# Will this change to a Trainium2 kernel pass its check?

The kernel runs 3 model parts in a row (gemma270, modernb, openelm) on the 8 cores of one Trainium2 chip. It is written with Tile and Bass and kept as a source tree under src/, which a build step joins into one file. The check builds it, runs it in the instruction-level simulator with the race detector on, and compares the outputs with a reference. The source before the change passes.

## The change

~~~diff
--- a/src/common/acttable.py
+++ b/src/common/acttable.py
@@ -20,6 +20,10 @@
         if self.used:
             after(self.core, section, *self.used)
         self.load, self.used = section, [section]
+    def switch(self, func):
+        if SETS[func.name] != self.set:
+            self.set = SETS[func.name]
+            self.core.nc.scalar.preload_act_table_set(self.set)
     def __call__(self, out, in_, func, **kw):
         self.want(func.name)
         done = self.core.nc.scalar.activation(out, in_, func, **kw)
--- a/src/common/gated.py
+++ b/src/common/gated.py
@@ -1,4 +1,4 @@
-from src.common.hw import ALU, BF16, F32, P
+from src.common.hw import ALU, BANK_F32, BF16, F32, P
 from src.common.pipe import Pipe
 LAG = 2
 class Step:
@@ -8,31 +8,38 @@
         sizes = [m for _, m in self.tiles]
         cuts = [i for i in range(len(sizes)) if i == 0 or sizes[i] != sizes[i - 1]] + [len(sizes)]
         return [(slice(a, b), sizes[a]) for a, b in zip(cuts, cuts[1:])]
+def places(pipe, banks):
+    return [(pipe.bank(b, [BANK_F32]), 0, b) for b in banks]
 class Gated:
-    def __init__(self, pipe, steps, n, banks, hid, func, source, out, r=None):
+    def __init__(self, pipe, steps, n, ring, hid, func, source, out, r=None):
         core = pipe.core
-        self.pipe, self.nc, self.steps, self.banks, self.hid, self.func = pipe, core.nc, steps, banks, hid, func
+        self.pipe, self.nc, self.steps, self.ring, self.hid, self.func = pipe, core.nc, steps, ring, hid, func
         self.source, self.out_bank, self.r, self.n = source, out[1], r, n
         most = max(len(s.tiles) for s in steps)
-        ring = [pipe.bank(b, [most * 2 * n]) for b in banks]
         pipe.adopt(out[0], [out[1]])
-        self.views = [[self.view(ring[t % len(ring)], len(s.tiles), j) for j in range(2)] for t, s in enumerate(steps)]
+        self.views = [[self.view(t, len(s.tiles), j) for j in range(2)] for t, s in enumerate(steps)]
         self.acts = [core.tmp("act", [P, most, n], BF16) for _ in range(2)]
         self.gates = [core.tmp("gate", [P, most, n], F32) for _ in range(2)] if r is not None else []
-    def view(self, bank, k, j):
-        return bank[:, 0 : k * 2 * self.n].rearrange("p (f j n) -> p f j n", f=k, j=2)[:, :, j, :]
+        self.projected = [set() for _ in steps]
+    def view(self, t, k, j):
+        tile, at, _ = self.ring[t % len(self.ring)]
+        return tile[:, at : at + k * 2 * self.n].rearrange("p (f j n) -> p f j n", f=k, j=2)[:, :, j, :]
     def bank(self, t):
-        return self.banks[t % len(self.banks)]
-    def project(self, t):
+        return self.ring[t % len(self.ring)][2]
+    def project(self, t, tiles=None):
         s, pe = self.steps[t], self.nc.tensor
+        tiles = [f for f in (range(len(s.tiles)) if tiles is None else tiles) if f not in self.projected[t]]
+        self.projected[t].update(tiles)
         def emit():
-            for f, (_, m) in enumerate(s.tiles):
+            for f in tiles:
+                m = s.tiles[f][1]
                 for j in range(2):
                     pairs = s.projections[f][j]
                     for i, (lhsT, rhs) in enumerate(pairs):
                         mm = pe.matmul(self.views[t][j][0:m, f, :], lhsT, rhs, start=i == 0, stop=i == len(pairs) - 1)
             return mm
-        self.pipe.pe(emit, reads=[self.source, *s.weights], banks=[self.bank(t)])
+        if tiles:
+            self.pipe.pe(emit, reads=[self.source, *s.weights], banks=[self.bank(t)])
     def scale(self, t):
         if self.r is not None:
             k = len(self.steps[t].tiles)
@@ -79,9 +86,9 @@
                     guests.pop(0)()
         for guest in guests:
             guest()
-def feed_forward(core, name, *args, behind=(), **how):
+def feed_forward(core, name, steps, n, banks, *args, behind=(), **how):
     pipe = Pipe(core, name)
-    gated = Gated(pipe, *args, **how)
+    gated = Gated(pipe, steps, n, places(pipe, banks), *args, **how)
     with pipe.section(gated.func, behind):
         gated.run()
     return pipe.anchors
--- a/src/gemma270/ffn.py
+++ b/src/gemma270/ffn.py
@@ -1,21 +1,26 @@
-from src.common.gated import Gated, Step
+from src.common.gated import Gated, Step, places
 from src.common.hw import ACT
 from src.common.matmul import cols
 from src.common.pipe import Pipe
 from src.gemma270.config import DIM_TILES, G_M2, HIDDEN_BANKS, HIDDEN_TILES
 from src.gemma270.project import Residual, add_normed, output_bank
 class Ffn:
-    def __init__(self, core, i, g, behind=(), guests=None):
+    def __init__(self, core, i, g):
         self.core, self.i, self.g = core, i, g
         self.bank, self.acc, self.sums = output_bank(core, g)
-        s, step = f"g{i}.", g.hidden_step
-        h, hid, r = (core.tile(s + t + g.tag) for t in ("h2", "hid", "r2"))
-        steps = [self.step(range(t, t + step), h, hid) for t in range(0, HIDDEN_TILES, step)]
-        pipe = Pipe(core, f"{s}ffn{g.tag}")
-        gated = Gated(pipe, steps, g.size, HIDDEN_BANKS, hid, ACT.Gelu_apprx_tanh, h, (self.bank, g.out_bank), r)
-        with pipe.section(gated.func, behind):
+        self.end = None
+    def gated(self, pipe, ring):
+        g, s = self.g, f"g{self.i}."
+        h, hid, r = (self.core.tile(s + t + g.tag) for t in ("h2", "hid", "r2"))
+        steps = [self.step(range(t, t + g.hidden_step), h, hid) for t in range(0, HIDDEN_TILES, g.hidden_step)]
+        return Gated(pipe, steps, g.size, ring, hid, ACT.Gelu_apprx_tanh, h, (self.bank, g.out_bank), r)
+    def section(self, guests=None):
+        pipe = Pipe(self.core, f"g{self.i}.ffn{self.g.tag}")
+        gated = self.gated(pipe, places(pipe, HIDDEN_BANKS))
+        with pipe.section(gated.func):
             gated.run(guests(pipe) if guests else ())
         self.end = pipe.anchors
+        return self
     def step(self, tiles, h, hid):
         c, s, w = tiles[0] // 4, f"g{self.i}.", self.core.stream
         gate, up, down = (w[f"{s}w_{kind}{c}"] for kind in ("gate", "up", "down"))
--- /dev/null
+++ b/src/gemma270/last.py
@@ -0,0 +1,59 @@
+from src.common.arena import view
+from src.common.hw import ACT, ALU, P
+from src.common.pipe import Pipe
+from src.gemma270.config import A, B, DIM_TILES, G_M2, GROUPS
+N = 32
+SUM_BANK = 1
+def odd(t):
+    return t[..., 0:64].rearrange("p k (i s) -> p k i s", s=2)[..., 1] if len(t.shape) == 3 else t[:, 0:64].rearrange("p (i s) -> p i s", s=2)[..., 1]
+class Last:
+    def __init__(self, core):
+        self.core, self.nc = core, core.nc
+        self.sq, self.z, self.old, self.log, self.r = (core.tile("g.last_" + t) for t in ("sq", "z", "old", "log", "r"))
+        self.ones, self.gains = core.tile("ones"), core.tile("gains")
+    def cut(self, t, g):
+        at = N * GROUPS.index(g)
+        return t[..., at : at + N]
+    def gather(self, g):
+        self.nc.gpsimd.tensor_copy(self.cut(self.old[:], g), odd(self.core.tile("g.x" + g.tag)[:]))
+    def steps(self, pipe, ffn, sums):
+        g, nc = ffn.g, self.nc
+        y, bank = odd(ffn.acc), g.out_bank
+        pipe.adopt(ffn.bank, [bank])
+        eps = self.core.tile(f"g{ffn.i}.eps2{g.tag}")
+        gain = self.core.gain_block(G_M2 + 5 * ffn.i, DIM_TILES, N)
+        sq, z, log = (self.cut(t[:], g) for t in (self.sq, self.z, self.log))
+        def add_up():
+            for k in range(DIM_TILES):
+                done = nc.tensor.matmul(sums[0], self.ones[:], sq[:, k, :], start=k == 0, stop=k == DIM_TILES - 1)
+            return done
+        return [
+            lambda: pipe.act(lambda: nc.scalar.activation(sq, y, ACT.Square), writes=[(self.sq, g.tag)], banks=[bank]),
+            lambda: pipe.pe(add_up, reads=[(self.sq, g.tag), self.ones], banks=[sums[1]]),
+            lambda: pipe.dve(lambda: nc.vector.tensor_tensor(log, sums[0], odd(eps[:]), ALU.add), reads=[eps], writes=[(self.log, g.tag)], banks=[sums[1]]),
+            lambda: pipe.dve(lambda: nc.vector.tensor_tensor(z, y, gain, ALU.mult), reads=[self.gains], writes=[(self.z, g.tag)], banks=[bank]),
+        ]
+    def guests(self, ffn):
+        sums = ffn.bank[:, DIM_TILES * A.size : DIM_TILES * A.size + N], A.out_bank
+        return lambda pipe: self.steps(pipe, ffn, sums)
+    def section(self, ffn):
+        pipe = Pipe(self.core, "g1.last")
+        tile = pipe.bank(SUM_BANK, [512])
+        square, add_up, take, scale = self.steps(pipe, ffn, (tile[:, 0:N], SUM_BANK))
+        act, v, out = self.nc.scalar, self.nc.vector, self.core.tile("m.x")
+        shape = [P, DIM_TILES, 2 * N]
+        with pipe.section(ACT.Exp):
+            square()
+            pipe.fill(tile, SUM_BANK, 1)
+            add_up()
+            take(), scale()
+            pipe.act(lambda: act.activation(self.log[:], self.log[:], ACT.Ln), reads=[self.log], writes=[self.log])
+            pipe.act(lambda: act.activation(self.r[:], self.log[:], ACT.Exp, scale=-0.5), reads=[self.log], writes=[self.r])
+            pipe.fill(tile, SUM_BANK, 4)
+            spread = self.r[:].unsqueeze(1).to_broadcast(shape)
+            pipe.dve(lambda: v.tensor_tensor(self.z[:], self.z[:], spread, ALU.mult), reads=[self.z, self.r], writes=[self.z])
+            for step, to, tiles in ((0, slice(0, 5), slice(0, 5)), (1, slice(5, 6), slice(0, 1))):
+                emit = lambda: v.tensor_tensor(out[:, to], self.old[:, tiles], self.z[:, tiles], ALU.add)
+                pipe.dve(emit, reads=[self.old, self.z], writes=[(out, step)])
+        return pipe.anchors
+
--- a/src/gemma270/plan.py
+++ b/src/gemma270/plan.py
@@ -2,21 +2,27 @@
 from src.common.hw import BF16, F32, I32
 from src.common.stream import rows_of
 from src.gemma270.config import A, DIM_TILES, GROUPS, HIDDEN_TILES, LAYERS, TOKENS
-STAGES = ["g0.front", "g0.first", "g0.attendB", "g0.ffnA", "g0.behindA", "g0.ffnB", "g1.behindB", "g1.ffnA", "g1.behindA", "g1.ffnB", "g1.postB"]
+STAGES = ["g0.front", "g0.first", "g0.attendB", "g0.ffnA", "g0.behindA", "g0.ffnB", "g1.behindB", "g1.behindA", "g1.ffnB", "g1.postB"]
 ATTEND = [("g0.first", "g0.attendB"), ("g1.behindB", "g1.behindA")]
 HOME = [("g0.first", "g0.behindA"), ("g1.behindB", "g1.behindA")]
 MADE = [("g0.front", "g0.front"), ("g0.behindA", "g1.behindB")]
+FFN = [("g0.ffnA", "g0.ffnB"), ("g1.behindA", "g1.ffnB")]
 NEXT = dict(zip(STAGES, STAGES[1:]))
 def buffers():
     n = TOKENS
     b = [
         Buf("g.x_rows", [2, 640], BF16, "load", "g0.front", parts=80),
         Buf("g.turn_rows", [2, 2, 128], BF16, "load", "g0.front", parts=80),
-        Buf("g.cos", [n], F32, "load", "g1.ffnA"),
-        Buf("g.sin", [n], F32, "load", "g1.ffnA"),
+        Buf("g.cos", [n], F32, "load", "g1.behindA"),
+        Buf("g.sin", [n], F32, "load", "g1.behindA"),
         Buf("g.key_pos", [256], I32, "load", "g0.front"),
         Buf("g.mask", [256], BF16, "load", "g1.behindA"),
         Buf("g.go", [1], F32, "load", "end"),
+        Buf("g.last_sq", [DIM_TILES, 64], BF16, "g1.ffnB", "g1.postB"),
+        Buf("g.last_z", [DIM_TILES, 64], F32, "g1.ffnB", "g1.postB"),
+        Buf("g.last_old", [DIM_TILES, 64], F32, "g1.ffnB", "g1.postB"),
+        Buf("g.last_log", [64], F32, "g1.ffnB", "g1.postB"),
+        Buf("g.last_r", [64], F32, "g1.ffnB", "g1.postB"),
         *(Buf(f"g.work_{x}Q", [512], F32, "g0.front", "g0.first") for x in "ab"),
     ]
     for g in GROUPS:
@@ -27,7 +33,7 @@
     for i in range(LAYERS):
         for k, g in enumerate(GROUPS):
             s, t, m = f"g{i}.", g.tag, g.size
-            made, att, home, ffn = MADE[i][k], ATTEND[i][k], HOME[i][k], s + "ffn" + t
+            made, att, home, ffn = MADE[i][k], ATTEND[i][k], HOME[i][k], FFN[i][k]
             b += [
                 Buf(s + "h" + t, [DIM_TILES, m], BF16, made, made),
                 Buf(s + "k" + t, [2, m], BF16, made, home),
@@ -40,7 +46,7 @@
                 Buf(s + "mix" + t, [2, 4, m], BF16, att, home),
                 Buf(s + "h2" + t, [DIM_TILES, m], BF16, home, ffn),
                 Buf(s + "r2" + t, [m], F32, home, ffn),
-                Buf(s + "eps2" + t, [m], F32, home, NEXT[ffn]),
+                Buf(s + "eps2" + t, [m], F32, home, "m.qkv" if i else NEXT[ffn]),
                 Buf(s + "hid" + t, [HIDDEN_TILES, m], BF16, ffn, NEXT[ffn]),
             ]
     return b
--- a/src/gemma270/project.py
+++ b/src/gemma270/project.py
@@ -59,27 +59,6 @@
         self.scaled(self.z)
     def add(self):
         self.pipe.dve(lambda: self.nc.vector.tensor_tensor(self.x[:], self.x[:], self.z[:], ALU.add), reads=[self.x, self.z], writes=[self.x])
-class Last(Residual):
-    def __init__(self, pipe, ffn, sums):
-        core, n, g = pipe.core, 32, ffn.g
-        odd = lambda t: t[..., 0:64].rearrange("p k (i s) -> p k i s", s=2)[..., 1] if len(t.shape) == 3 else t[:, 0:64].rearrange("p (i s) -> p i s", s=2)[:, :, 1]
-        shape = [P, DIM_TILES, n]
-        tiles = core.tmp("sq", shape, BF16), core.tmp("work_a", shape, F32), core.tmp("rstd_ln", [P, n], F32), core.tmp("rstd", [P, n], F32)
-        eps2 = core.tile(f"g{ffn.i}.eps2{g.tag}")
-        super().__init__(pipe, g, (odd(ffn.acc), g.out_bank), sums, G_M2 + 5 * ffn.i, eps2, tiles)
-        self.shape, self.n, self.old, self.eps2_odd = shape, n, odd(self.x[:]), odd(eps2[:])
-        self.sum_view = sums[0][:, sums[1] : sums[1] + n]
-        self.out = core.tile("m.x")
-    def scale(self):
-        gain = self.core.gain_block(self.first_gain, DIM_TILES, self.n)
-        self.pipe.dve(lambda: self.nc.vector.tensor_tensor(self.z[:], self.y, gain, ALU.mult), reads=[self.gains], writes=[self.z], banks=[self.bank])
-    def take(self):
-        emit = lambda: self.nc.vector.tensor_tensor(self.log[:], self.sum_view, self.eps2_odd, ALU.add)
-        self.pipe.dve(emit, reads=[self.plus], writes=[self.log], banks=[self.sum_bank])
-    def add(self):
-        for step, out, tiles in ((0, slice(0, 5), slice(0, 5)), (1, slice(5, 6), slice(0, 1))):
-            emit = lambda: self.nc.vector.tensor_tensor(self.out[:, out, 32:64], self.old[:, tiles], self.z[:, tiles, :], ALU.add)
-            self.pipe.dve(emit, reads=[self.x, self.z], writes=[(self.out, ("B", step))])
 class Output(Residual):
     def __init__(self, pipe, i, g, y, sums, tiles):
         view_of = view(y[0], DIM_TILES, g.size, start=y[1])
--- a/src/gemma270/stretches.py
+++ b/src/gemma270/stretches.py
@@ -2,7 +2,7 @@
 from src.common.pipe import Pipe
 from src.gemma270.attend import BANK_KEYS, Attention
 from src.gemma270.config import A, B, DIM_TILES
-from src.gemma270.project import Last, Output, norm_tiles
+from src.gemma270.project import Output, norm_tiles
 from src.gemma270.qkv import KeysValues, Queries
 def finish(out, before=lambda: None, between=lambda: None):
     out.square()
@@ -185,37 +185,25 @@
         kv.value()
         q.square(pipe, 0)
     return pipe.anchors, q
-def behind_a(core, i, ffn):
-    pipe = Pipe(core, f"g{i}.behindA")
+def turn_queries(core, q):
+    pipe = Pipe(core, "g1.turnB")
+    q.adopt(pipe)
+    with pipe.section():
+        for part in range(len(q.places)):
+            for step in q.turn(pipe, part):
+                step()
+def behind_a(core, ffn):
+    pipe = Pipe(core, "g1.behindA")
     wide, two = pipe.bank(0, [3 * BANK_KEYS]), pipe.bank(4, [2 * BANK_KEYS])
-    att = WideAttention(pipe, i, wide, two, ffn.bank)
-    res = ffn.residual(pipe, (two, 768, 5), norm_tiles(core, A.size))
-    out = Output(pipe, i, B, (wide, 1024, 2), (two, 800, 5), norm_tiles(core, B.size))
-    with pipe.section(ACT.Exp):
-        res.square()
-        att.run(
-            scores=lambda: (res.scale(), res.add_up()),
-            top=res.take,
-            scores3=lambda: pipe.fill(ffn.bank, 3, 3),
-            top3=res.rstd,
-            normalize3=lambda: (res.norm(), res.add()),
-        )
+    gated = ffn.gated(pipe, [(wide, 0, 0), (wide, 512, 1), (two, 0, 4)])
+    att = WideAttention(pipe, 1, wide, two, ffn.bank)
+    out = Output(pipe, 1, B, (wide, 1024, 2), (two, 800, 5), norm_tiles(core, B.size))
+    with pipe.section(ACT.Exp):
+        att.run(scores3=lambda: pipe.fill(ffn.bank, 3, 3))
         out.project()
-        finish(out, lambda: pipe.fill(two, 4, 2), lambda: pipe.fill(two, 4, 10))
-    return pipe.anchors
-def last(core, ffn):
-    pipe = Pipe(core, "g1.last")
-    sums = pipe.bank(1, [BANK_KEYS])
-    pipe.adopt(ffn.bank, [B.out_bank])
-    res = Last(pipe, ffn, (sums, 0, 1))
-    with pipe.section(ACT.Exp):
-        res.square()
-        pipe.fill(sums, 1, 1)
-        res.add_up()
-        res.scale()
-        res.take()
-        res.rstd()
-        pipe.fill(sums, 1, 4)
-        res.norm(), res.add()
-    return pipe.anchors
+        rest = lambda: (gated.project(0), gated.project(1), gated.project(2, range(2)))
+        finish(out, lambda: gated.project(0, range(2)), rest)
+        core.act.switch(gated.func)
+        gated.run()
+    ffn.end = pipe.anchors
 
--- a/src/modernb/plan.py
+++ b/src/modernb/plan.py
@@ -12,7 +12,7 @@
         Buf("m.key_pos", [512], I32, "late", "late"),
         Buf("m.gap", [512], F32, "late", "late"),
         Buf("m.mask", [512], BF16, "late", "m.att"),
-        Buf("m.x", [DIM_TILES, n], BF16, "g1.behindA", "m.att"),
+        Buf("m.x", [DIM_TILES, n], BF16, "g1.postB", "m.att"),
         Buf("m.x1", [DIM_TILES, n], F32, "m.att", "m.ffn"),
         Buf("m.xb", [DIM_TILES, n], BF16, "m.att", "m.att"),
         Buf("m.h", [DIM_TILES, n], BF16, "m.qkv", "m.qkv"),
--- a/src/modernb/qkv.py
+++ b/src/modernb/qkv.py
@@ -8,11 +8,6 @@
 PART = [P, HALF, TOKENS]
 def exchange(core):
     return Exchange(core, [core.tile("m.keys"), core.tile("m.vals")], 2)
-def take(core, engine):
-    src = core.tile("g.xA")[:].rearrange("p k (i s) -> p k i s", s=2)[:, :, :, 1]
-    dst = core.tile("m.x")[:, :, 0:32]
-    engine.tensor_copy(dst[:, 0:5, :], src)
-    engine.tensor_copy(dst[:, 5, :], src[:, 0, :])
 class Turned:
     def __init__(self, pipe, weight, scale, plain, rotated):
         core = pipe.core
--- a/src/schedule.py
+++ b/src/schedule.py
@@ -7,6 +7,7 @@
 from src.gemma270 import config as g_config, front as g_front, load as g_load, output as g_output, plan as g_plan, qkv as g_qkv, stretches
 from src.gemma270.config import A, B
 from src.gemma270.ffn import Ffn
+from src.gemma270.last import Last
 from src.modernb import attend as m_attend, config as m_config, ffn as m_ffn, load as m_load, plan as m_plan, qkv as m_qkv
 from src.openelm import attend as o_attend, cache as o_cache, config as o_config, ffn as o_ffn, output as o_output, plan as o_plan, project as o_project, qkv as o_qkv
 STAGES = ["load"] + g_plan.STAGES[:3] + ["late"] + g_plan.STAGES[3:]
@@ -79,34 +80,36 @@
     end = stretches.attend_b(core)
     with behind(core, *end):
         late_tables(core)
-    _, q = stretches.between(core, Ffn(core, 0, A))
+    _, q = stretches.between(core, Ffn(core, 0, A).section())
     ex = g_qkv.exchange(core, 1)
     g_qkv.send(core, 1, A, ex)
     core.stream.release("g0.w_o")
-    ffn = Ffn(core, 0, B, guests=lambda pipe: q.guests(pipe, [0]))
+    ffn = Ffn(core, 0, B).section(lambda pipe: q.guests(pipe, [0]))
     core.stream.release(*g_plan.gated_weights(0))
     return ffn, ex
 def second_layer(core, before, ex):
     _, q = stretches.behind_b(core, 1, before)
     sent = g_qkv.send(core, 1, B, ex)
     ex.close()
-    core.stream.hold(core.tile("g1.keysB"), core.tile("g1.valsB"))
     core.stream.under_way(2)
     core.stream.queue([*m_plan.weights(core.ins)[2:], *o_plan.cache(core)])
     core.stream.release("g1.w_k", "g1.w_v", "g1.w_q")
-    ffn = Ffn(core, 1, A, guests=lambda pipe: q.guests(pipe, [0, 1]))
-    stretches.behind_a(core, 1, ffn)
+    stretches.turn_queries(core, q)
+    a, b = Ffn(core, 1, A), Ffn(core, 1, B)
+    stretches.behind_a(core, a)
+    core.stream.release("g1.w_o")
+    last = Last(core)
     with behind(core, sent):
-        m_qkv.take(core, core.nc.gpsimd)
+        for g in (A, B):
+            last.gather(g)
         for name in ("m.q", "o.q"):
             core.nc.gpsimd.memset(core.tile(name)[:], 0.0)
     ex = m_qkv.exchange(core)
-    core.stream.release("g1.w_o")
-    ffn = Ffn(core, 1, B)
+    b.section(last.guests(a))
     core.stream.release(*g_plan.gated_weights(1))
-    stretches.last(core, ffn)
-    return ffn, ex
-def modernb(core, before, ex):
+    last.section(b)
+    return (a, b), ex
+def modernb(core, ffns, ex):
     weights = o_plan.weights(core.ins)
     end = m_qkv.front(core)
     m_qkv.send(core, ex)
@@ -116,7 +119,8 @@
     core.stream.hold_sent(core.tile("m.k"), core.tile("m.v"))
     core.stream.queue(weights[:5])
     with behind(core, *end):
-        before.add(warm=False)
+        for ffn in ffns:
+            ffn.add(warm=False)
         for g in (A, B):
             g_output.rows(core, g, (0, 3))
         for n in range(5):
~~~

## Review

The change moves the FFN of group A in layer 1 into the attention section behind_a. The stretches in the diff put their sections on Pipe from src/common/pipe.py. This look asks how Pipe orders engines, how bank and adopt allocate or track PSUM tiles, and what section and anchors do.

~~~text
$ cat -n src/common/pipe.py | sed -n '1,80p'
1	from contextlib import contextmanager
2	from src.common.hw import BANK_BYTES, BANK_F32, F32, width
3	from src.common.order import after
4	PE, DVE, ACTE = "pe", "dve", "act"
5	class Pipe:
6	    def __init__(self, core, name):
7	        self.core, self.name = core, name
8	        nc = core.nc
9	        self.engines = {PE: nc.tensor, DVE: nc.vector, ACTE: nc.scalar}
10	        if core.pipe_sems is None:
11	            core.pipe_sems = {e: core.tc.alloc_semaphore(f"pipe_{e}") for e in self.engines}
12	        self.sem = core.pipe_sems
13	        self.count = dict.fromkeys(self.engines, 0)
14	        self.seen = {e: dict.fromkeys(self.engines, 0) for e in self.engines}
15	        self.knew = {}
16	        self.parts = {}
17	        self.bank_users = {}
18	        self.bank_tiles = {}
19	        self.used = {}
20	        self.anchors = []
21	    def bank(self, first, shape, dtype=F32):
22	        tile = self.core.arena.bank(first, shape, dtype)
23	        size = width(dtype)
24	        for n in shape:
25	            size *= n
26	        return self.adopt(tile, range(first, first + -(-size // BANK_BYTES)))
27	    def adopt(self, tile, banks):
28	        for b in banks:
29	            self.bank_tiles.setdefault(b, []).append(tile)
30	        return tile
31	    @contextmanager
32	    def section(self, func=None, behind=()):
33	        core, done = self.core, {}
34	        with core.tc.tile_critical(name=self.name, done=done) as section:
35	            if func is not None:
36	                core.act.enter(section, func)
37	            yield
38	            for tile, steps in self.used.values():
39	                for e, n in steps.items():
40	                    done.setdefault((self.sem[e], n), []).append(tile)
41	            for e, n in self.count.items():
42	                if n:
43	                    done.setdefault((self.sem[e], n), [])
44	        after(core, section, *behind)
45	        nc = core.nc
46	        self.anchors = [nc.tensor.nop(), nc.vector.nop(), nc.scalar.nop()]
47	        for x in self.anchors:
48	            after(core, x, section)
49	    def cells(self, item):
50	        tile, part = item if isinstance(item, tuple) else (item, None)
51	        mine = self.parts.setdefault(id(tile), {})
52	        cell = mine.setdefault(part, [None, {}])
53	        return tile, cell, list(mine.values()) if part is None else [cell] + ([mine[None]] if None in mine else [])
54	    def needs(self, e, reads, writes, banks):
55	        out = {}
56	        def want(f, n):
57	            if n > self.seen[e][f]:
58	                out[f] = max(out.get(f, 0), n)
59	        for x in reads:
60	            for writer, _ in self.cells(x)[2]:
61	                if writer and (writer[0] != e or e != PE):
62	                    want(*writer)
63	        for x in writes:
64	            for writer, readers in self.cells(x)[2]:
65	                for f, n in [*([writer] if writer else []), *readers.items()]:
66	                    if f != e or e != PE:
67	                        want(f, n)
68	        for b in banks:
69	            for f, n in self.bank_users.get(b, {}).items():
70	                if f != e:
71	                    want(f, n)
72	        covered = lambda f, n: any(g != f and self.knew[g, m].get(f, 0) >= n for g, m in out.items())
73	        return {f: n for f, n in out.items() if not covered(f, n)}
74	    def step(self, e, emit, reads=(), writes=(), banks=(), single=True):
75	        engine = self.engines[e]
76	        needs = sorted(self.needs(e, reads, writes, banks).items())
77	        for f, n in needs:
78	            for g, m in {**self.knew[f, n], f: n}.items():
79	                self.seen[e][g] = max(self.seen[e][g], m)
80	        carried = needs.pop() if needs and single and e != PE else None
~~~

The accumulators of group A now stay in PSUM until the delayed add. This look asks how src/gemma270/project.py defines output_bank, norm_tiles and Residual, with their banks and tiles.

~~~text
$ cat -n src/gemma270/project.py | sed -n '1,80p'
1	from src.common import norms
2	from src.common.arena import view
3	from src.common.hw import ACT, ALU, BF16, F32, P
4	from src.common.matmul import chain, cols
5	from src.gemma270.config import DIM, DIM_TILES, EPS, G_A2, G_M, G_M2
6	def output_bank(core, g):
7	    n = g.size
8	    bank = core.arena.bank(g.out_bank, [DIM_TILES * n])
9	    own = g.sum_bank == g.out_bank
10	    return bank, view(bank, DIM_TILES, n), bank[:, DIM_TILES * n : (DIM_TILES + 1) * n] if own else None
11	def norm_tiles(core, n):
12	    shape = [P, DIM_TILES, n]
13	    return core.tmp("sq", shape, BF16), core.tmp("work_a", shape, F32), core.tmp("rstd_ln", [P, n], F32), core.tmp("rstd", [P, n], F32)
14	class Norm:
15	    def __init__(self, pipe, g, sums, tiles):
16	        core = pipe.core
17	        self.pipe, self.core, self.nc, self.g = pipe, core, core.nc, g
18	        self.sq, self.z, self.log, self.r = tiles
19	        self.shape = [P, DIM_TILES, g.size]
20	        self.sum_view, self.sum_bank = sums[0][:, sums[1] : sums[1] + g.size], sums[2]
21	        self.gains, self.ones = core.tile("gains"), core.tile("ones")
22	    def squares(self, x, reads=(), banks=()):
23	        self.pipe.act(lambda: self.nc.scalar.activation(self.sq[:], x, ACT.Square), reads=reads, writes=[self.sq], banks=banks)
24	    def add_up(self):
25	        def emit():
26	            for k in range(DIM_TILES):
27	                done = self.nc.tensor.matmul(self.sum_view, self.ones[:], self.sq[:, k, :], start=k == 0, stop=k == DIM_TILES - 1)
28	            return done
29	        self.pipe.pe(emit, reads=[self.sq, self.ones], banks=[self.sum_bank])
30	    def times(self, out, tile, x, first_gain, reads=(), banks=()):
31	        emit = lambda: self.nc.vector.tensor_tensor(out, x, self.core.gain_block(first_gain, DIM_TILES, self.g.size), ALU.mult)
32	        self.pipe.dve(emit, reads=[self.gains, *reads], writes=[tile], banks=banks)
33	    def factors(self, out=None):
34	        act, out, eps = self.nc.scalar, self.r if out is None else out, self.core.eps(DIM * EPS)
35	        self.pipe.act(lambda: act.activation(self.log[:], self.sum_view, ACT.Ln, bias=eps), reads=[self.core.tile("eps")], writes=[self.log], banks=[self.sum_bank])
36	        self.pipe.act(lambda: act.activation(out[:], self.log[:], ACT.Exp, scale=-0.5), reads=[self.log], writes=[out])
37	    def scaled(self, out):
38	        emit = lambda: self.nc.vector.tensor_tensor(out[:], self.z[:], self.r[:].unsqueeze(1).to_broadcast(self.shape), ALU.mult)
39	        self.pipe.dve(emit, reads=[self.z, self.r], writes=[out])
40	class Residual(Norm):
41	    def __init__(self, pipe, g, y, sums, first_gain, plus, tiles):
42	        super().__init__(pipe, g, sums, tiles)
43	        (self.y, self.bank), self.first_gain, self.plus = y, first_gain, plus
44	        self.x = self.core.tile("g.x" + g.tag)
45	    def square(self):
46	        self.squares(self.y, banks=[self.bank])
47	    def scale(self):
48	        self.times(self.z[:], self.z, self.y, self.first_gain, banks=[self.bank])
49	    def take(self):
50	        emit = lambda: self.nc.vector.tensor_tensor(self.log[:], self.sum_view, self.plus[:], ALU.add)
51	        self.pipe.dve(emit, reads=[self.plus], writes=[self.log], banks=[self.sum_bank])
52	    def rstd(self):
53	        if self.plus is None:
54	            return self.factors()
55	        act = self.nc.scalar
56	        self.pipe.act(lambda: act.activation(self.log[:], self.log[:], ACT.Ln), reads=[self.log], writes=[self.log])
57	        self.pipe.act(lambda: act.activation(self.r[:], self.log[:], ACT.Exp, scale=-0.5), reads=[self.log], writes=[self.r])
58	    def norm(self):
59	        self.scaled(self.z)
60	    def add(self):
61	        self.pipe.dve(lambda: self.nc.vector.tensor_tensor(self.x[:], self.x[:], self.z[:], ALU.add), reads=[self.x, self.z], writes=[self.x])
62	class Last(Residual):
63	    def __init__(self, pipe, ffn, sums):
64	        core, n, g = pipe.core, 32, ffn.g
65	        odd = lambda t: t[..., 0:64].rearrange("p k (i s) -> p k i s", s=2)[..., 1] if len(t.shape) == 3 else t[:, 0:64].rearrange("p (i s) -> p i s", s=2)[:, :, 1]
66	        shape = [P, DIM_TILES, n]
67	        tiles = core.tmp("sq", shape, BF16), core.tmp("work_a", shape, F32), core.tmp("rstd_ln", [P, n], F32), core.tmp("rstd", [P, n], F32)
68	        eps2 = core.tile(f"g{ffn.i}.eps2{g.tag}")
69	        super().__init__(pipe, g, (odd(ffn.acc), g.out_bank), sums, G_M2 + 5 * ffn.i, eps2, tiles)
70	        self.shape, self.n, self.old, self.eps2_odd = shape, n, odd(self.x[:]), odd(eps2[:])
71	        self.sum_view = sums[0][:, sums[1] : sums[1] + n]
72	        self.out = core.tile("m.x")
73	    def scale(self):
74	        gain = self.core.gain_block(self.first_gain, DIM_TILES, self.n)
75	        self.pipe.dve(lambda: self.nc.vector.tensor_tensor(self.z[:], self.y, gain, ALU.mult), reads=[self.gains], writes=[self.z], banks=[self.bank])
76	    def take(self):
77	        emit = lambda: self.nc.vector.tensor_tensor(self.log[:], self.sum_view, self.eps2_odd, ALU.add)
78	        self.pipe.dve(emit, reads=[self.plus], writes=[self.log], banks=[self.sum_bank])
79	    def add(self):
80	        for step, out, tiles in ((0, slice(0, 5), slice(0, 5)), (1, slice(5, 6), slice(0, 1))):
~~~

The numbers of the banks, sizes and steps come from constants not yet printed. This look asks what values src/gemma270/config.py gives to the groups, the output banks, HIDDEN_BANKS, HIDDEN_TILES and DIM_TILES.

~~~text
$ grep -rnE .+ src/gemma270/config.py
1:LAYERS = 2
2:DIM_TILES = 5
3:DIM = 640
4:HEADS = 4
5:HEAD = 256
6:HIDDEN_TILES = 16
7:EPS = 1e-6
8:TOKENS = 160
9:class Group:
10:    def __init__(self, tag, first, size, hidden_step, **banks):
11:        self.tag, self.first, self.size = tag, first, size
12:        self.cols = slice(first, first + size)
13:        self.blocks = size // 32
14:        self.first_block = first // 32
15:        self.key_tiles = size // 16
16:        self.hidden_step = hidden_step
17:        self.out_bank, self.sum_bank, self.query_banks = banks["out"], banks["sums"], banks["queries"]
18:A = Group("A", 0, 64, 4, out=3, sums=3, queries=(6,))
19:B = Group("B", 64, 96, 2, out=2, sums=1, queries=(6, 2))
20:GROUPS = (A, B)
21:HIDDEN_BANKS = (0, 1, 7)
22:KEY_BANK, VALUE_BANK = 4, 5
23:G_A, G_QN, G_KN, G_A2, G_M, G_M2 = 0, 10, 14, 18, 28, 38
24:def gain_row(ins, name, first, count):
25:    return ins[f"gemma270_{name}"].rearrange("l (k p) -> (l k) p", p=128), first, count, 1
26:def early_gains(ins):
27:    return [gain_row(ins, *x) for x in (("g_a", G_A, 10), ("g_kn", G_KN, 4), ("g_qn", G_QN, 4))]
28:def late_gains(ins):
29:    return [gain_row(ins, *x) for x in (("g_a2", G_A2, 10), ("g_m", G_M, 10), ("g_m2", G_M2, 10))]
~~~

The diff gives buffers other first and last stages in src/gemma270/plan.py. This look asks how src/common/arena.py places SBUF buffers and PSUM banks, and when a tile is allocated.

~~~text
$ cat -n src/common/arena.py | sed -n '1,80p'
1	from src.common.hw import BANK_BYTES, BANK_F32, BF16, F32, P, width
2	SBUF_BYTES = 207 * 1024
3	SCRATCH_BYTES = 30 * 1024
4	class Buf:
5	    def __init__(self, name, shape, dtype, first, last, parts=P):
6	        self.name, self.shape, self.dtype, self.first, self.last, self.parts = name, list(shape), dtype, first, last, parts
7	        size = width(dtype)
8	        for n in shape:
9	            size *= n
10	        self.bytes = -(-size // 32) * 32
11	        self.offset = None
12	def lay_out(bufs, stages):
13	    order = {s: i for i, s in enumerate(stages)}
14	    top, done = 0, []
15	    for b in sorted(bufs, key=lambda b: -b.bytes):
16	        lo, hi = order[b.first], order[b.last]
17	        assert lo <= hi, b.name
18	        near = sorted((d for d in done if order[d.first] <= hi and order[d.last] >= lo), key=lambda d: d.offset)
19	        at = 0
20	        for d in near:
21	            if at + b.bytes <= d.offset:
22	                break
23	            at = max(at, d.offset + d.bytes)
24	        b.offset = at
25	        done.append(b)
26	        top = max(top, at + b.bytes)
27	    return top
28	class Arena:
29	    def __init__(self, tc, stack, bufs, stages):
30	        self.bufs = {b.name: b for b in bufs}
31	        assert len(self.bufs) == len(bufs)
32	        self.fixed = lay_out(bufs, stages)
33	        self.ring_bytes = (SBUF_BYTES - SCRATCH_BYTES - self.fixed) // 64 * 64
34	        assert self.ring_bytes > 0
35	        self.sbuf = stack.enter_context(tc.sbuf_pool(name="arena", bufs=1))
36	        self.psum = stack.enter_context(tc.psum_pool(name="banks", bufs=1))
37	        self.at = 0
38	        self.count = 0
39	        self.tiles = {}
40	    def tile(self, name):
41	        if name not in self.tiles:
42	            b = self.bufs[name]
43	            self.tiles[name] = self.sbuf.tile([b.parts, *b.shape], b.dtype, name=f"a_{b.name}", tag=f"a_{b.name}", offset=b.offset)
44	        return self.tiles[name]
45	    def chunk(self, name, shape, dtype=BF16, parts=P):
46	        at, self.at = self.last_chunk = self.next_chunk(shape, dtype)
47	        return self.sbuf.tile([parts, *shape], dtype, name=f"w_{name}", tag=f"w_{name}", offset=self.fixed + at)
48	    def next_chunk(self, shape, dtype=BF16):
49	        size = width(dtype)
50	        for n in shape:
51	            size *= n
52	        size = -(-size // 64) * 64
53	        at = self.at if self.at + size <= self.ring_bytes else 0
54	        return at, at + size
55	    def bank(self, first, shape, dtype=F32, parts=P):
56	        size = width(dtype)
57	        for n in shape:
58	            size *= n
59	        banks = -(-size // BANK_BYTES)
60	        assert first + banks <= 8
61	        self.count += 1
62	        whole = self.psum.tile([P, banks * BANK_F32 * 4 // width(dtype)], dtype, name=f"b{first}_{self.count}", tag=f"b{first}_{self.count}", offset=first * BANK_BYTES)
63	        return whole
64	def view(tile, *dims, parts=P, start=0):
65	    n = 1
66	    for d in dims:
67	        n *= d
68	    flat = tile[0:parts, start : start + n]
69	    if len(dims) == 1:
70	        return flat
71	    names = "abcd"[: len(dims)]
72	    return flat.rearrange(f"p ({' '.join(names)}) -> p {' '.join(names)}", **dict(zip(names, dims)))
~~~

Ffn.__init__ calls output_bank, and both Ffn objects now come before behind_a, so b takes bank 2 (config line 19) before wide takes banks 0 to 2, and b is used after. This look asks which lines of the docs pages name the explicit offset of pool.tile and the order of users.

~~~text
$ grep -rnE 'offset=N|offset=[a-z0-9]|same bytes|stale tile|later tile|earlier tile|first write waits' docs
(library or docs, not printed)
~~~

The search pointed to docs/trainium-docs/programming-models/02-tile.md lines 29 to 69: tiles at explicit offsets may overlap, and the first write to a tile waits for the last use of the tiles written before it on the same bytes. This look asks what those lines say of allocation before use and of a tile still used later.

~~~text
$ cat -n docs/trainium-docs/programming-models/02-tile.md | sed -n '44,72p'
(library or docs, not printed)
~~~

Accumulators of A lie in bank 3 until a.add in modernb. This look asks which banks and tiles m_qkv.front uses in src/modernb/qkv.py.

~~~text
$ cat -n src/modernb/qkv.py | sed -n '1,80p'
1	from src.common.exchange import Exchange
2	from src.common.hw import ACT, ALU, BF16, F32, P
3	from src.common.matmul import cols, project
4	from src.common.pipe import Pipe
5	from src.modernb.config import DIM_TILES, G_A, TOKENS
6	from src.modernb.norm import LayerNorm
7	HALF = DIM_TILES // 2
8	PART = [P, HALF, TOKENS]
9	def exchange(core):
10	    return Exchange(core, [core.tile("m.keys"), core.tile("m.vals")], 2)
11	def take(core, engine):
12	    src = core.tile("g.xA")[:].rearrange("p k (i s) -> p k i s", s=2)[:, :, :, 1]
13	    dst = core.tile("m.x")[:, :, 0:32]
14	    engine.tensor_copy(dst[:, 0:5, :], src)
15	    engine.tensor_copy(dst[:, 5, :], src[:, 0, :])
16	class Turned:
17	    def __init__(self, pipe, weight, scale, plain, rotated):
18	        core = pipe.core
19	        self.pipe, self.core, self.nc, self.weight, self.scale = pipe, core, core.nc, weight, scale
20	        self.h, self.turn, self.cos, self.sin = core.tile("m.h"), core.tile("turn"), core.tile("m.cos"), core.tile("m.sin")
21	        self.plain, self.rotated = plain, rotated
22	        self.raw = core.tmp("m_raw", [P, DIM_TILES, TOKENS], BF16)
23	    def view(self, place, half):
24	        n = HALF * TOKENS
25	        return place[0][:, n * half : n * half + n]
26	    def project(self, half):
27	        def emit():
28	            for o in range(HALF):
29	                out = self.view(self.plain, half).rearrange("p (k n) -> p k n", n=TOKENS)[:, o, :]
30	                done = project(self.core, out, self.weight, cols(HALF * half + o), self.h, DIM_TILES)
31	            return done
32	        self.pipe.pe(emit, reads=[self.h, self.weight], banks=[self.plain[1]])
33	    def copy(self, half):
34	        raw = self.raw[:, HALF * half : HALF * half + HALF, :].rearrange("p k n -> p (k n)")
35	        emit = lambda: self.nc.scalar.activation(raw, self.view(self.plain, half), ACT.Copy, scale=self.scale)
36	        self.pipe.act(emit, writes=[(self.raw, half)], banks=[self.plain[1]])
37	    def rotate(self, half):
38	        raw = self.raw[:, HALF * half : HALF * half + HALF, :].rearrange("p k n -> p (k n)")
39	        emit = lambda: self.nc.tensor.matmul(self.view(self.rotated, half), self.turn[:], raw, start=True, stop=True)
40	        self.pipe.pe(emit, reads=[(self.raw, half), self.turn], banks=[self.rotated[1]])
41	    def products(self, half, a, b):
42	        v, spread = self.nc.vector, lambda t: t[:].unsqueeze(1).to_broadcast(PART)
43	        raw = self.raw[:, HALF * half : HALF * half + HALF, :]
44	        self.pipe.dve(lambda: v.tensor_tensor(a[:], raw, spread(self.cos), ALU.mult), reads=[(self.raw, half), self.cos], writes=[a])
45	        x = self.view(self.rotated, half).rearrange("p (k n) -> p k n", n=TOKENS)
46	        self.pipe.dve(lambda: v.tensor_tensor(b[:], x, spread(self.sin), ALU.mult), reads=[self.sin], writes=[b], banks=[self.rotated[1]])
47	class Front:
48	    def __init__(self, core):
49	        self.core, self.nc = core, core.nc
50	        pipe = self.pipe = Pipe(core, "m.front")
51	        self.banks = {b: pipe.bank(b, [512]) for b in (0, 1, 3, 4, 5, 6, 7)}
52	        place = lambda b: (self.banks[b], b)
53	        self.k, self.v, self.q, self.h, x = (core.tile("m." + t) for t in ("k", "v", "q", "h", "x"))
54	        self.norm = LayerNorm(pipe, self.h, x, x, G_A, place(6))
55	        self.keys = Turned(pipe, core.stream["m.w_k"], 1.0, place(5), place(3))
56	        self.queries = Turned(pipe, core.stream["m.w_q"], 0.125, place(4), place(7))
57	        self.a, self.b = [core.tmp("m_a", PART, F32, 2) for _ in range(2)], [core.tmp("m_b", PART, F32, 2) for _ in range(2)]
58	    def key(self, half):
59	        a, b, k = self.a[half], self.b[half], self.k[:, HALF * half : HALF * half + HALF, :]
60	        self.keys.products(half, a, b)
61	        self.pipe.dve(lambda: self.nc.vector.tensor_tensor(k, a[:], b[:], ALU.add), reads=[a, b], writes=[(self.k, half)])
62	    def query(self, half):
63	        a, b = self.a[half], self.b[half]
64	        self.queries.products(half, a, b)
65	        def emit():
66	            for head in range(2):
67	                rows = slice(64 * head, 64 * head + 64)
68	                done = self.nc.vector.tensor_tensor(self.q[rows, HALF * half : HALF * half + HALF, head, :], a[rows], b[rows], ALU.add)
69	            return done
70	        self.pipe.dve(emit, reads=[a, b], writes=[(self.q, half)], single=False)
71	    def value(self, half):
72	        weight, bank = self.core.stream["m.w_v"], half
73	        ps, out = self.banks[bank][0:TOKENS, 0:384], slice(384 * half, 384 * half + 384)
74	        def emit():
75	            for d in range(DIM_TILES):
76	                done = self.nc.tensor.matmul(ps, self.h[:, d, :], weight[:, d, out], start=d == 0, stop=d == DIM_TILES - 1)
77	            return done
78	        self.pipe.pe(emit, reads=[self.h, weight], banks=[bank])
79	        self.pipe.act(lambda: self.nc.scalar.copy(self.v[:, out], ps), writes=[(self.v, half)], banks=[bank])
80	    def run(self):
~~~

Ffn.add now runs for a and b after m_qkv.front. This look asks what the remaining lines of src/gemma270/ffn.py say of residual, add, accumulators and the sums.

~~~text
$ cat -n src/gemma270/ffn.py | sed -n '1,60p'
1	from src.common.gated import Gated, Step
2	from src.common.hw import ACT
3	from src.common.matmul import cols
4	from src.common.pipe import Pipe
5	from src.gemma270.config import DIM_TILES, G_M2, HIDDEN_BANKS, HIDDEN_TILES
6	from src.gemma270.project import Residual, add_normed, output_bank
7	class Ffn:
8	    def __init__(self, core, i, g, behind=(), guests=None):
9	        self.core, self.i, self.g = core, i, g
10	        self.bank, self.acc, self.sums = output_bank(core, g)
11	        s, step = f"g{i}.", g.hidden_step
12	        h, hid, r = (core.tile(s + t + g.tag) for t in ("h2", "hid", "r2"))
13	        steps = [self.step(range(t, t + step), h, hid) for t in range(0, HIDDEN_TILES, step)]
14	        pipe = Pipe(core, f"{s}ffn{g.tag}")
15	        gated = Gated(pipe, steps, g.size, HIDDEN_BANKS, hid, ACT.Gelu_apprx_tanh, h, (self.bank, g.out_bank), r)
16	        with pipe.section(gated.func, behind):
17	            gated.run(guests(pipe) if guests else ())
18	        self.end = pipe.anchors
19	    def step(self, tiles, h, hid):
20	        c, s, w = tiles[0] // 4, f"g{self.i}.", self.core.stream
21	        gate, up, down = (w[f"{s}w_{kind}{c}"] for kind in ("gate", "up", "down"))
22	        projections = [[[(x[:, k, cols(f % 4)], h[:, k, :]) for k in range(DIM_TILES)] for x in (gate, up)] for f in tiles]
23	        downs = [[(self.acc[:, o, :], down[:, f % 4, cols(o)], hid[:, f, :]) for o in range(DIM_TILES)] for f in tiles]
24	        return Step([(f, 128) for f in tiles], projections, [gate, up], downs, [down])
25	    def residual(self, pipe, sums, tiles):
26	        plus = self.core.tile(f"g{self.i}.eps2{self.g.tag}")
27	        pipe.adopt(self.bank, [self.g.out_bank])
28	        return Residual(pipe, self.g, (self.acc, self.g.out_bank), sums, G_M2 + 5 * self.i, plus, tiles)
29	    def add(self, **how):
30	        plus = self.core.tile(f"g{self.i}.eps2{self.g.tag}")
31	        add_normed(self.core, self.g, self.acc, self.sums, self.end[0], G_M2 + 5 * self.i, plus, **how)
~~~

The qkv lines show m.front taking bank 3 (line 51) and rotating keys there (lines 55, 39-40); ffn.py line 31 reads acc of A, bank 3, in add. The Tile page lets the first write to a tile wait for the last use of tiles written before it on the same bytes. This look asks what add_normed reads.

~~~text
$ cat -n src/gemma270/project.py | sed -n '79,140p'
79	    def add(self):
80	        for step, out, tiles in ((0, slice(0, 5), slice(0, 5)), (1, slice(5, 6), slice(0, 1))):
81	            emit = lambda: self.nc.vector.tensor_tensor(self.out[:, out, 32:64], self.old[:, tiles], self.z[:, tiles, :], ALU.add)
82	            self.pipe.dve(emit, reads=[self.x, self.z], writes=[(self.out, ("B", step))])
83	class Output(Residual):
84	    def __init__(self, pipe, i, g, y, sums, tiles):
85	        view_of = view(y[0], DIM_TILES, g.size, start=y[1])
86	        super().__init__(pipe, g, (view_of, y[2]), sums, G_A2 + 5 * i, None, tiles)
87	        s = f"g{i}."
88	        self.second_gain, self.weight = G_M + 5 * i, self.core.stream[s + "w_o"]
89	        self.mix, self.h, self.r2, self.eps2 = (self.core.tile(s + t + g.tag) for t in ("mix", "h2", "r2", "eps2"))
90	    def project(self, tiles=range(DIM_TILES)):
91	        def emit():
92	            for o in tiles:
93	                done = chain(self.core, self.y[:, o, :], [(self.weight[:, 2 * a + e, cols(o)], self.mix[:, e, a, :]) for a in range(4) for e in range(2)])
94	            return done
95	        self.pipe.pe(emit, reads=[self.mix, self.weight], banks=[self.bank])
96	    def add_normed(self):
97	        self.square(), self.add_up(), self.scale(), self.rstd(), self.norm(), self.add()
98	    def second(self):
99	        self.times(self.h[:], self.h, self.x[:], self.second_gain, reads=[self.x])
100	    def second_square(self):
101	        self.squares(self.x[:], reads=[self.x])
102	    def second_rstd(self):
103	        self.factors(self.r2)
104	        emit = lambda: self.nc.vector.tensor_scalar(self.eps2[:], self.sum_view, DIM * EPS, (DIM * EPS) ** 2, ALU.mult, ALU.add)
105	        self.pipe.dve(emit, writes=[self.eps2], banks=[self.sum_bank])
106	def add_normed(core, g, ps, sums, last, first_gain, plus=None, warm=True):
107	    n, x, v = g.size, core.tile("g.x" + g.tag), core.nc.vector
108	    shape = [P, DIM_TILES, n]
109	    sums = core.arena.bank(g.sum_bank, [n])[:, 0:n] if sums is None else sums
110	    core.warm.fill(last, 600 * warm)
111	    done = norms.column_sums(core, sums, norms.squares(core, ps, [DIM_TILES, n]), DIM_TILES)
112	    core.warm.fill(done, 2400 * warm)
113	    z = core.tmp("work_a", shape, F32)
114	    v.tensor_tensor(z[:], ps, core.gain_block(first_gain, DIM_TILES, n), ALU.mult)
115	    r = norms.rstd(core, sums, DIM, EPS, plus=plus)
116	    v.tensor_tensor(z[:], z[:], r[:].unsqueeze(1).to_broadcast(shape), ALU.mult)
117	    v.tensor_tensor(x[:], x[:], z[:], ALU.add)
~~~

Lines 106-117 make add_normed square ps and read ps, the bank 3 accumulator of A. Line 118 of src/schedule.py puts the add under behind(core, *end). This look asks what src/common/order.py makes of behind and after.

~~~text
$ cat -n src/common/order.py | sed -n '1,50p'
1	from contextlib import ExitStack, contextmanager
2	from concourse import mybir
3	def ins_of(x):
4	    inner = getattr(x, "ins", x)
5	    return x if isinstance(inner, (tuple, list)) else inner
6	def after(core, later, *earlier):
7	    info = mybir.DependencyInfo(mybir.DependencyClass.NoSync, mybir.DependencyReason.DATA)
8	    for e in earlier:
9	        core.tc.add_manual_dep(ins_of(later), ins_of(e).name, info, reason="order set by hand")
10	def as_written(core, *engines):
11	    names = {"PE": mybir.EngineType.PE, "DVE": mybir.EngineType.DVE, "ACT": mybir.EngineType.Activation, "Pool": mybir.EngineType.Pool, "SP": mybir.EngineType.SP}
12	    return core.tc.manual_schedule(engines={names[e] for e in engines})
13	@contextmanager
14	def behind(core, *earlier):
15	    with ExitStack() as stack:
16	        for e in earlier:
17	            stack.enter_context(core.tc.issue_after(ins_of(e)))
18	        yield
~~~

The first eighty lines of src/modernb/qkv.py do not show what front returns. This look asks what the run of Front emits and whether the end that schedule line 111 keeps comes after the whole m.front section.

~~~text
$ cat -n src/modernb/qkv.py | sed -n '80,125p'
80	    def run(self):
81	        keys, queries, norm, fill = self.keys, self.queries, self.norm, lambda n: self.pipe.fill(self.banks[0], 0, n)
82	        with self.pipe.section(ACT.Exp):
83	            norm.run(fill)
84	            for half in range(2):
85	                keys.project(half)
86	                keys.copy(half)
87	            keys.rotate(0)
88	            self.key(0)
89	            queries.project(0)
90	            queries.copy(0)
91	            keys.rotate(1)
92	            self.key(1)
93	            queries.project(1)
94	            queries.copy(1)
95	            queries.rotate(0)
96	            self.query(0)
97	            self.value(0)
98	            queries.rotate(1)
99	            self.query(1)
100	            self.value(1)
101	            self.pipe.pad(self.banks[0], 0, 33)
102	        return self.pipe.anchors
103	def front(core):
104	    return Front(core).run()
105	def send(core, ex):
106	    k, v, keys, vals = (core.tile("m." + t) for t in ("k", "v", "keys", "vals"))
107	    ex.gather(keys[:].rearrange("p r k n -> p r (k n)"), k[:].rearrange("p k n -> p (k n)"), "R p f -> S p R f", keys)
108	    ex.gather(vals[:], v[:], "R (j i) e -> S (R i) j e", vals, i=16)
~~~

Line 102 of qkv.py returns anchors after m.front. A deadlock verdict would rest on issue_after being binding for the add's instructions emitted inside behind. Line 62 of the Tile page names a compile stop for a single instruction whose source tile and destination tile are different tiles that share bytes. This look asks which lines of that page describe issue_after, manual dependencies and the compile's stop on a cycle.

~~~text
$ grep -rnE 'issue_after|[Dd]eadlock|add_manual_dep' docs/trainium-docs/programming-models/02-tile.md
(library or docs, not printed)
~~~

The Tile page, line 556, says issue_after gives each instruction traced in its block on the engine of the given one a NoSync edge to it (not a collective's ready signals, and perhaps not a critical section on several engines), so add instructions on PE, DVE and ACT queue after the m.front anchors. The question for the check is whether the bank 3 cycle stops the build.

## Verdict

1. The change keeps both layer-one Ffn objects until modernb and calls add for A and B under behind(core, *end), after m_qkv.front. Before, behind_a consumed A's accumulator; only B was added late.
2. A's accumulator is bank 3 and B's bank 2 (config 18-19). Front allocates banks 0, 1, 3, 4, 5, 6, 7 (qkv 51), leaving out 2; keys.rotate writes bank 3 (qkv 39, 55, 87).
3. Arena.bank places each tile at its bank's offset in one pool (arena 62). The Tile page, line 48, makes a first write wait for the last use of tiles written earlier there. So m.front waits for a.add, which reads that accumulator (ffn 31, project 111-114).
4. The anchors follow the m.front section (pipe 46-48), and behind puts the add's DVE multiply after them (order 14-17, page line 556). m.front waits for a.add and a.add for m.front: a cycle, likely a deadlock.
5. Closed: B's bank 2 allocated before wide: first written after it, so page line 48 orders it.
6. Open, weighed lower: SBUF room with the new buffers, Square under the Gelu table, the removed hold, and sums started in A's bank while its accumulator is read.

Forecast: deadlock.

## The check

~~~text
tile_stack_gemma270_modernb_openelm.py: 47 modules, 2426 lines
E   concourse.bass_interp.DeadlockException: Deadlock detected!
E   Tile w_o.w_ox_3537 (needed by I-6247, InstRemoteWaitInc from src/common/stream.py:23) is waiting for a slot of tag 'w_o.w_ox' (without tag= or offset=, a tile's tag is its name) of pool 'arena' (bufs=1); live tiles on the bytes of that tag's free slots: w_m.w_k_1934.
E   Tile w_o.w_oy_3547 (needed by I-6252, InstRemoteWaitInc from src/common/stream.py:23) is waiting for a slot of tag 'w_o.w_oy' (without tag= or offset=, a tile's tag is its name) of pool 'arena' (bufs=1); live tiles on the bytes of that tag's free slots: w_m.w_k_1934, w_m.w_q_2302, w_m.w_v_1940.
E   Tile w_o.w_gate_4630 (needed by I-6317, InstRemoteWaitInc from src/common/stream.py:23) is waiting for a slot of tag 'w_o.w_gate' (without tag= or offset=, a tile's tag is its name) of pool 'arena' (bufs=1); live tiles on the bytes of that tag's free slots: w_m.w_o_2308, w_m.w_q_2302.
E   Tile w_o.w_up_4636 (needed by I-6322, InstRemoteWaitInc from src/common/stream.py:23) is waiting for a slot of tag 'w_o.w_up' (without tag= or offset=, a tile's tag is its name) of pool 'arena' (bufs=1); live tiles on the bytes of that tag's free slots: w_m.w_gate_2314, w_m.w_o_2308.
E   Tile b3_57_3287 (needed by I-6206, InstRemoteWaitInc from src/common/pipe.py:34) is waiting for a slot of tag 'b3_57' (without tag= or offset=, a tile's tag is its name) of pool 'banks' (bufs=1); live tiles on the bytes of that tag's free slots: b3_45_2347.
E   Tile b2_74_3984 (needed by I-6263, InstRemoteWaitInc from src/common/pipe.py:34) is waiting for a slot of tag 'b2_74' (without tag= or offset=, a tile's tag is its name) of pool 'banks' (bufs=1); live tiles on the bytes of that tag's free slots: b2_46_2348.
E   Tile a_m.hid_4237 (needed by I-6305, InstRemoteWaitInc from src/common/pipe.py:34) is waiting for a slot of tag 'a_m.hid' (without tag= or offset=, a tile's tag is its name) of pool 'arena' (bufs=1); live tiles on the bytes of that tag's free slots: a_m.keys_2910.
E   Tile w_o.w_down_4641 (needed by I-6327, InstRemoteWaitInc from src/common/stream.py:23) is waiting for a slot of tag 'w_o.w_down' (without tag= or offset=, a tile's tag is its name) of pool 'arena' (bufs=1); live tiles on the bytes of that tag's free slots: w_m.w_gate_2314, w_m.w_up_2893.
E   Tile act_5066 (needed by I-6333, InstRemoteWaitInc from src/common/pipe.py:34) is waiting for a slot of tag 'act' (without tag= or offset=, a tile's tag is its name) of pool 'scratch' (bufs=2); all of that tag's slots are held by act_4242, act_4243.
E   If the tiles on a line above must be live at the same time, raise bufs= for their tag or give some of them another tag.
E   If tiles on the same bytes must be live at the same time, give one of them other bytes, for example with offset= or a larger ring window.
Core 0 deadlocked waiting for tile slot w_o.w_ox_3537 (space=SB, bytes=1572864, tag=Some("w_o.w_ox_arena_95")) in I-6247
Core 0 deadlocked waiting for tile slot w_o.w_oy_3547 (space=SB, bytes=1572864, tag=Some("w_o.w_oy_arena_95")) in I-6252
Core 0 deadlocked waiting for tile slot w_o.w_gate_4630 (space=SB, bytes=1376256, tag=Some("w_o.w_gate_arena_95")) in I-6317
Core 0 deadlocked waiting for tile slot w_o.w_up_4636 (space=SB, bytes=1376256, tag=Some("w_o.w_up_arena_95")) in I-6322
Core 0 deadlocked waiting for tile slot b3_57_3287 (space=PSUM, bytes=262144, tag=Some("b3_57_banks_98")) in I-6206
Core 0 deadlocked waiting for tile slot b2_74_3984 (space=PSUM, bytes=262144, tag=Some("b2_74_banks_98")) in I-6263
Core 0 deadlocked waiting for tile slot a_m.hid_4237 (space=SB, bytes=147456, tag=Some("a_m.hid_arena_95")) in I-6305
Core 0 deadlocked waiting for tile slot w_o.w_down_4641 (space=SB, bytes=1572864, tag=Some("w_o.w_down_arena_95")) in I-6327
Core 0 deadlocked waiting for tile slot act_5066 (space=SB, bytes=65536, tag=Some("act_scratch_101")) in I-6333
(cores stuck: [0]; every core's waits and its program are in check.log)
1 failed
~~~

## Finding the cause

The output shows one side of the expected cycle: b3_57, a tile at bank 3 needed at pipe.py line 34, waits for live b3_45. This look asks how LayerNorm of m.front uses its bank and through which engine steps, since bank 6 could then carry the rotated keys.

~~~text
$ grep -rnE .+ src/modernb/norm.py
1:from src.common.hw import ACT, ALU, BF16, F32, P
2:from src.modernb.config import DIM, DIM_TILES, EPS, TOKENS
3:SHAPE = [P, DIM_TILES, TOKENS]
4:class LayerNorm:
5:    def __init__(self, pipe, out, x, xb, first_gain, sums):
6:        core = pipe.core
7:        self.pipe, self.core, self.nc, self.out, self.x, self.xb = pipe, core, core.nc, out, x, xb
8:        self.sums, self.bank = [sums[0][:, TOKENS * j : TOKENS * (j + 1)] for j in range(2)], sums[1]
9:        self.gain = core.gain_block(first_gain, DIM_TILES, TOKENS)
10:        self.c, self.z, self.sq = core.tmp("work_b", SHAPE, F32), core.tmp("work_a", SHAPE, F32), core.tmp("sq", SHAPE, BF16)
11:        self.log, self.r = core.tmp("rstd_ln", [P, TOKENS], F32), core.tmp("rstd", [P, TOKENS], F32)
12:        self.ones, self.gains, self.eps = core.tile("ones"), core.tile("gains"), core.eps(DIM * EPS)
13:    def column_sums(self, j, tile):
14:        def emit():
15:            for k in range(DIM_TILES):
16:                done = self.nc.tensor.matmul(self.sums[j], self.ones[:], tile[:, k, :], start=k == 0, stop=k == DIM_TILES - 1)
17:            return done
18:        self.pipe.pe(emit, reads=[self.ones, tile], banks=[self.bank])
19:    def mean(self):
20:        self.column_sums(0, self.xb)
21:    def center(self):
22:        emit = lambda: self.nc.vector.scalar_tensor_tensor(self.c[:], self.sums[0].unsqueeze(1).to_broadcast(SHAPE), -1.0 / DIM, self.x[:], ALU.mult, ALU.add)
23:        self.pipe.dve(emit, reads=[self.x], writes=[self.c], banks=[self.bank])
24:    def square(self):
25:        self.pipe.act(lambda: self.nc.scalar.activation(self.sq[:], self.c[:], ACT.Square), reads=[self.c], writes=[self.sq])
26:    def scale(self):
27:        self.pipe.dve(lambda: self.nc.vector.tensor_tensor(self.z[:], self.c[:], self.gain, ALU.mult), reads=[self.c, self.gains], writes=[self.z])
28:    def rstd(self):
29:        self.column_sums(1, self.sq)
30:        act = self.nc.scalar
31:        self.pipe.act(lambda: act.activation(self.log[:], self.sums[1], ACT.Ln, bias=self.eps), reads=[self.core.tile("eps")], writes=[self.log], banks=[self.bank])
32:        self.pipe.act(lambda: act.activation(self.r[:], self.log[:], ACT.Exp, scale=-0.5), reads=[self.log], writes=[self.r])
33:    def norm(self, tiles):
34:        n = tiles.stop - tiles.start
35:        emit = lambda: self.nc.vector.tensor_tensor(self.out[:, tiles, :], self.z[:, tiles, :], self.r[:].unsqueeze(1).to_broadcast([P, n, TOKENS]), ALU.mult)
36:        self.pipe.dve(emit, reads=[self.z, self.r], writes=[(self.out, tiles.start)])
37:    def run(self, fill=lambda n: None):
38:        self.mean()
39:        fill(3)
40:        self.center()
(46 lines in all)
~~~

Ffn.add of A now sums squares in A's own bank 3, where its accumulator lies. This look asks how column_sums, squares and rstd in src/common/norms.py order these reads and writes, and through which instructions.

~~~text
$ grep -rnE .+ src/common/norms.py
1:from src.common.hw import ACT, ALU, BF16, F32, P
2:def column_sums(core, out, src, tiles, ones=None):
3:    ones = core.tile("ones") if ones is None else ones
4:    for k in range(tiles):
5:        done = core.nc.tensor.matmul(out, ones[:], src[:, k, :], start=k == 0, stop=k == tiles - 1)
6:    return done
7:def rstd(core, sums, n, eps, tag="rstd", bufs=2, out=None, plus=None):
8:    parts, size = sums.shape
9:    log = core.tmp("rstd_ln", [P, size], F32, bufs)
10:    if out is None:
11:        out = core.tmp(tag, [P, size], F32, bufs)
12:    if plus is None:
13:        core.act(log[0:parts], sums, ACT.Ln, bias=core.eps(n * eps)[0:parts])
14:    else:
15:        core.nc.vector.tensor_tensor(log[0:parts], sums, plus[:], ALU.add)
16:        core.act(log[0:parts], log[0:parts], ACT.Ln)
17:    core.act(out[0:parts], log[0:parts], ACT.Exp, scale=-0.5)
18:    return out
19:def squares(core, src, shape, tag="sq"):
20:    sq = core.tmp(tag, [P, *shape], BF16)
21:    core.nc.scalar.activation(sq[:], src, ACT.Square)
22:    return sq
23:def rms(core, sums, x, shape, n, eps, gap=0):
24:    last = column_sums(core, sums, squares(core, x, shape), shape[0])
25:    core.warm.fill(last, gap)
26:    return rstd(core, sums, n, eps)
27:def rms_scale(core, out, x, gains, sums, n, eps, gap=1200):
28:    shape = list(x.shape[1:])
29:    z = core.tmp("work_a", [P, *shape], F32)
30:    core.nc.vector.tensor_tensor(z[:], x[:], gains, ALU.mult)
31:    r = rms(core, sums, x[:], shape, n, eps, gap)
32:    return core.nc.vector.tensor_tensor(out, z[:], r[:].unsqueeze(1).to_broadcast([P, *shape]), ALU.mult)
~~~

The names b3_57, b3_45, b2_74 and b2_46 are in the printed output. This look asks what check.log adds of the instructions that hold b3_45 and of I-6206, the InstRemoteWaitInc that waits for the bank 3 slot.

~~~text
$ grep -rnE 'b3_45|b3_57|I-6206' check.log
2:Core 0, ins I-6222, InstNoOp from src/common/pipe.py:34 deadlocked waiting for instruction I-6206, InstRemoteWaitInc from src/common/pipe.py:34 to start in instruction I-6222
3:Core 0, ins I-3308, BassTileCriticalSection from src/common/pipe.py:34 deadlocked waiting for instruction I-6206, InstRemoteWaitInc from src/common/pipe.py:34 to start in instruction I-3308
36:Core 0, ins I-3501, InstRemoteWaitInc from src/common/pipe.py:34 deadlocked waiting for instruction I-6206, InstRemoteWaitInc from src/common/pipe.py:34 to complete in instruction I-3501
267:Core 0, ins I-3598, InstMatmult from src/gemma270/output.py:13 deadlocked waiting for instruction I-6206, InstRemoteWaitInc from src/common/pipe.py:34 to start in instruction I-3598
5354:Core 0, ins I-5505, BassTilePoolBoundary (release boundary of pool banks) from src/main.py:11 deadlocked waiting for instruction I-6206, InstRemoteWaitInc from src/common/pipe.py:34 to complete in instruction I-5505
8908:Core 0 deadlocked waiting for tile slot b3_57_3287 (space=PSUM, bytes=262144, tag=Some("b3_57_banks_98")) in instruction I-6206
11317:I-2402:  PE Matmult out=[sym_ap(b3_45_2347)] in=[sym_ap(a_zeros_117), sym_ap(a_zeros_117)] start_tensor_calc=True stop_tensor_calc=True tile_size=(128, 128) tile_position=(0, 0)  layer=timed_kernel
11318:I-2403:  PE Matmult out=[sym_ap(b3_45_2347)] in=[sym_ap(a_zeros_117), sym_ap(a_zeros_117)] start_tensor_calc=True stop_tensor_calc=True tile_size=(128, 128) tile_position=(0, 0)  layer=timed_kernel
11319:I-2404:  PE Matmult out=[sym_ap(b3_45_2347)] in=[sym_ap(a_zeros_117), sym_ap(a_zeros_117)] start_tensor_calc=True stop_tensor_calc=True tile_size=(128, 128) tile_position=(0, 0)  update:S[pipe_pe]++1 layer=timed_kernel
11357:I-2442:  PE Matmult out=[sym_ap(b3_45_2347)] in=[sym_ap(turned_2360), sym_ap(a_g1.valsA_1586)] start_tensor_calc=True stop_tensor_calc=False tile_size=(128, 128) tile_position=(0, 0)  layer=timed_kernel
11358:I-2443:  PE Matmult out=[sym_ap(b3_45_2347)] in=[sym_ap(turned_2360), sym_ap(a_g1.valsA_1586)] start_tensor_calc=False stop_tensor_calc=False tile_size=(128, 128) tile_position=(0, 0)  layer=timed_kernel
11359:I-2444:  PE Matmult out=[sym_ap(b3_45_2347)] in=[sym_ap(turned_2360), sym_ap(a_g1.valsA_1586)] start_tensor_calc=False stop_tensor_calc=False tile_size=(128, 128) tile_position=(0, 0)  layer=timed_kernel
11360:I-2445:  PE Matmult out=[sym_ap(b3_45_2347)] in=[sym_ap(turned_2360), sym_ap(a_g1.valsA_1586)] start_tensor_calc=False stop_tensor_calc=False tile_size=(128, 128) tile_position=(0, 0)  layer=timed_kernel
11361:I-2446:  PE Matmult out=[sym_ap(b3_45_2347)] in=[sym_ap(turned_2360), sym_ap(a_g1.valsB_1588)] start_tensor_calc=False stop_tensor_calc=False tile_size=(128, 128) tile_position=(0, 0)  layer=timed_kernel
11362:I-2447:  PE Matmult out=[sym_ap(b3_45_2347)] in=[sym_ap(turned_2360), sym_ap(a_g1.valsA_1586)] start_tensor_calc=False stop_tensor_calc=False tile_size=(128, 128) tile_position=(0, 0)  layer=timed_kernel
[cut]
~~~

The log's line 8908 shows I-6206 waiting for the slot of b3_57; norm.py lines 13-31 show the sums of bank 6 read early through pipe steps. This look asks what the PSUM page says of order within one bank.

~~~text
$ cat -n docs/trainium-docs/memories/02-psum.md | sed -n '176,206p'
(library or docs, not printed)
~~~

The lines read from norm.py stop at center in its run. This look asks whether the last lines of LayerNorm touch the sums of bank 6 again after the norm steps that precede the key projection.

~~~text
$ cat -n src/modernb/norm.py | sed -n '37,46p'
37	    def run(self, fill=lambda n: None):
38	        self.mean()
39	        fill(3)
40	        self.center()
41	        self.square()
42	        self.scale()
43	        self.rstd()
44	        fill(4)
45	        for half in (slice(0, 3), slice(3, 6)):
46	            self.norm(half)
~~~

Lines 37-46 of norm.py show no use of bank 6 after the normalisation. This run is to show whether the build finds an order once m.front leaves bank 3 alone, and what the simulator then reports.

The message names b3_57, the bank 3 tile of m.front, needed by I-6206 and waiting for the live b3_45, A's accumulator. In src/schedule.py, the loop over ffns in modernb runs a.add under behind(core, *end), so after m.front. The add reads that accumulator and its sums, both in bank 3 (project.py, output_bank and add_normed). Front in src/modernb/qkv.py allocates bank 3 and rotates keys there, so its first write waits for the add's last read, while the add waits for the m.front anchors. The loop that adds A late set this off; before, only B, in bank 2, was added late. The waits for b2_74, weights, m.hid and act likely follow from it.

~~~diff
--- a/src/modernb/qkv.py
+++ b/src/modernb/qkv.py
@@ -43,11 +43,11 @@
     def __init__(self, core):
         self.core, self.nc = core, core.nc
         pipe = self.pipe = Pipe(core, "m.front")
-        self.banks = {b: pipe.bank(b, [512]) for b in (0, 1, 3, 4, 5, 6, 7)}
+        self.banks = {b: pipe.bank(b, [512]) for b in (0, 1, 4, 5, 6, 7)}
         place = lambda b: (self.banks[b], b)
         self.k, self.v, self.q, self.h, x = (core.tile("m." + t) for t in ("k", "v", "q", "h", "x"))
         self.norm = LayerNorm(pipe, self.h, x, x, G_A, place(6))
-        self.keys = Turned(pipe, core.stream["m.w_k"], 1.0, place(5), place(3))
+        self.keys = Turned(pipe, core.stream["m.w_k"], 1.0, place(5), place(6))
         self.queries = Turned(pipe, core.stream["m.w_q"], 0.125, place(4), place(7))
         self.a, self.b = [core.tmp("m_a", PART, F32, 2) for _ in range(2)], [core.tmp("m_b", PART, F32, 2) for _ in range(2)]
     def key(self, half):
~~~

The build should find an order, since m.front no longer touches bank 3, and the rotated keys follow the norm's last read of bank 6 by the pipe's bank waits. The check will likely pass; what stays uncertain is the removed hold on g1.keysB and g1.valsB and the SBUF layout.

~~~text
tile_stack_gemma270_modernb_openelm.py: 47 modules, 2426 lines
Relative error of output 0 in the simulator: 5.278e-03
Relative error of output 1 in the simulator: 6.068e-03
Relative error of output 2 in the simulator: 6.617e-03
1 passed
~~~

The fix was run again with one part left out at a time (lines of the changed kernel):
- src/modernb/qkv.py:46: not needed, the check passes without it.
- src/modernb/qkv.py:50: needed, the last part left.

What is left of the fix, which passes:

~~~diff
--- a/src/modernb/qkv.py
+++ b/src/modernb/qkv.py
@@ -47,7 +47,7 @@
         place = lambda b: (self.banks[b], b)
         self.k, self.v, self.q, self.h, x = (core.tile("m." + t) for t in ("k", "v", "q", "h", "x"))
         self.norm = LayerNorm(pipe, self.h, x, x, G_A, place(6))
-        self.keys = Turned(pipe, core.stream["m.w_k"], 1.0, place(5), place(3))
+        self.keys = Turned(pipe, core.stream["m.w_k"], 1.0, place(5), place(6))
         self.queries = Turned(pipe, core.stream["m.w_q"], 0.125, place(4), place(7))
         self.a, self.b = [core.tmp("m_a", PART, F32, 2) for _ in range(2)], [core.tmp("m_b", PART, F32, 2) for _ in range(2)]
     def key(self, half):
~~~

## Why

The changed modernb in src/schedule.py runs add for both A and B under behind(core, *end), after m_qkv.front. A's add reads its accumulator in PSUM bank 3, while Front in src/modernb/qkv.py rotated its keys into another tile on bank 3. The output shows m.front's b3_57 waiting for a slot whose bytes held the live b3_45, A's accumulator. The add of A was itself placed behind m.front, so neither could go first, and Tile's scheduler stopped the build. With only the place of the rotated keys changed to bank 6, the check passed, though bank 3 stayed in Front's list. In these runs, the build failed when m.front wrote the bank of an accumulator still awaiting an add placed behind m.front, and held when it wrote no such bank.

Read before the verdict: src/common/pipe.py:1-80, src/gemma270/project.py:1-80, src/common/arena.py:1-80, docs/trainium-docs/programming-models/02-tile.md:44-72, src/modernb/qkv.py:1-80, src/gemma270/ffn.py:1-60, src/gemma270/project.py:79-140, src/common/order.py:1-50, src/modernb/qkv.py:80-125.
